# Will this change to a Trainium2 kernel pass its check?

The kernel runs 3 model parts in a row (siglip, confl, internlm) on the 8 cores of one Trainium2 chip. It is written with Tile and Bass and kept as a source tree under src/, which a build step joins into one file. The check builds it, runs it in the instruction-level simulator with the race detector on, and compares the outputs with a reference. The source before the change passes.

## The change

~~~diff
--- a/src/common/outputs.py
+++ b/src/common/outputs.py
@@ -8,6 +8,6 @@
     part = src.rearrange_multi_partition("(q i) w -> q i w", q=8)
     nc.gpsimd.remote_dma_broadcast_einops(every, part, remote_sem=sem, local_sem=s.sent, repeat="R q i w -> S (R i) q w")
 def store(eng, out, full):
-    view = lambda t: t.rearrange("(p r) c -> p (r c)", p=128)
+    view = lambda t: t.rearrange("(p r) c -> r p c", r=2)
     eng.dma_start(out=view(out), in_=view(full))
 
--- a/src/common/sems.py
+++ b/src/common/sems.py
@@ -1,5 +1,5 @@
 LOCAL = """zero up_pe up_act dn_pe dn_act dn_dve at_s at_m at_e at_p at_t
-at_c at_v at_x con_pool con_dve col_act fin fin1 fin2 res_in
+at_c at_v at_x con_pool con_dve col_act fin fin1 fin2 fin3 res_in
 vec_in2 vec_in3 n1_dve n1_pe n1_evd n1_act qk_pe qk_dve qk_act v_pe
 v_act v_dve res_pe res_act vec_in cst_dve vec_pe vec_dve rot_pe rot_dve
 rot_act tab_pe tab_dve tab_act glu_pe glu_act glu_dve cv_pe cv_dve cv_tr
--- a/src/internlm/scores.py
+++ b/src/internlm/scores.py
@@ -16,7 +16,6 @@
             x.then_inc(s.il_pe, 1)
         x = t.matmul(out[:, b, :], a["kTc"][:, b, :], a["qI"][:, b, :], start=b == 0, stop=b == B - 1, skip_group_check=True)
     x.then_inc(s.il_pe, 1)
-    hook()
     nc.scalar.wait_ge(s.il_pe, 6)
     nc.scalar.copy(a["sT"][:, :], ps).then_inc(s.il_act, 1)
     t.wait_ge(s.il_act, 1)
@@ -27,6 +26,7 @@
     for g in range(2):
         x = t.transpose(a.f32(3, 256)[:, g * 128 : g * 128 + 128], a["sT"][:, g * 128 : g * 128 + 128], a["ident32"][:, :])
     x.then_inc(s.il_pe, 1)
+    hook()
 def fresh(a):
     return a.bank[1][:, 256:258]
 def softmax(nc, a, s, gap):
--- a/src/schedule.py
+++ b/src/schedule.py
@@ -118,16 +118,21 @@
     warm(nc, a, 16, 0)
 def tail(nc, a, s, stream, ins, full):
     iplan.values(nc, a, stream, ins, 3)
-    outputs.send(nc, s, full[1], a["y1_1"][:, :], 1, s.yout1)
+    outputs.send(nc, s, full[2], a["y1_1"][:, :], 0, s.yout1)
     table(nc, a, ACT.Exp, 5)
     iqkv.project(nc, a, s, 6)
     iqkv.rotate(nc, a, s)
     scores.cached(nc, a, s, lambda: own.total(nc, a, s, 0, 5, 256))
     scores.softmax(nc, a, s, lambda: own.update(nc, a, s, 0, 5, 256, 0.5))
+    nc.sync.wait_ge(s.yout0, 16 * 8)
+    nc.sync.wait_ge(s.il_pe, 8)
+    nc.sync.nop().then_inc(s.fin, 1)
+    nc.scalar.wait_ge(s.yout1, 16 * 4)
+    nc.scalar.nop().then_inc(s.fin1, 1)
     own.average(nc, a, s, 0, 5)
     chain.final(nc, a, s, 0, 5)
     nc.gpsimd.wait_ge(s.y_dve, 4)
-    outputs.send(nc, s, full[1], a["y1_0"][:, :], 0, s.yout1)
+    outputs.send(nc, s, full[1], a["y1_0"][:, :], 0, s.yout0)
 def run(tc, ins, outs):
     nc = tc.nc
     ins = {n: t[(slice(None),) * len(t.shape)] for n, t in ins.items()}
@@ -136,8 +141,9 @@
         a.place(table)
     s, stream = Sems(tc), Stream(tc)
     vs, vc, vt = vectors.Vectors(), vectors.Columns(), vectors.Vectors()
-    full = [nc.dram_tensor(f"full{i}", list(o.shape), BF) for i, o in enumerate(outs[0:2])]
-    done = {(s.fin, 1): [full[0][:, :]], (s.fin1, 1): [full[1][:, :]], (s.fin2, 1): a.listed(None, range(8))}
+    rows = (outs[0], outs[1][0:256, :], outs[1][256:512, :])
+    full = [nc.dram_tensor(f"full{i}", list(o.shape), BF) for i, o in enumerate(rows)]
+    done = {(s.fin, 1): [full[0][:, :]], (s.fin1, 1): [full[2][:, :]], (s.fin3, 1): [full[1][:, :]], (s.fin2, 1): a.listed(None, range(8))}
     with tc.tile_critical(name="layers", done=done):
         prologue.first(nc, a, s, stream, ins, vs, vc, vt)
         prologue.later(nc, a, s, stream, ins)
@@ -147,13 +153,12 @@
         mix.project(nc, a, s, stream)
         mix.collect(nc, a, s)
         outputs.send_blocks(nc, s, a["y2all"][:, :, :], a["y2"][:, :], s.last)
-        for sem, fin in ((s.yout0, s.fin), (s.yout1, s.fin1)):
-            nc.sync.wait_ge(sem, 16 * 8)
-            nc.sync.nop().then_inc(fin, 1)
+        nc.scalar.wait_ge(s.yout0, 16 * 12)
+        nc.scalar.nop().then_inc(s.fin3, 1)
         nc.gpsimd.wait_ge(s.sent, 16 * (1 + 24 + 12 + 16 + 4 + 1))
         nc.gpsimd.wait_ge(s.last, 16)
         nc.gpsimd.nop().then_inc(s.fin2, 1)
-    for i in range(2):
-        outputs.store(nc.sync, outs[i], full[i])
+    for i in (0, 2, 1):
+        outputs.store(nc.sync, rows[i], full[i])
     nc.sync.dma_start(out=outs[2][:, :], in_=a["y2all"][:, :, :].rearrange("p q w -> p (q w)"))
 
~~~

## Review

The diff moves the sends of y1 and the waits on yout0 and yout1, so the counts on these semaphores decide much. Which lines in src/ send with outputs.send, wait on yout0 or yout1, or touch fin, fin1, fin2?

~~~text
$ grep -rnE 'yout[01]|outputs\.|s\.fin|fin[123]|\bfull\b|il_pe' src
src/schedule.py:20:def blocks(nc, a, s, stream, vs, vc, vt, full):
src/schedule.py:68:        outputs.send(nc, s, full[0], a[f"y0_{h}"][:, :], h, s.yout0)
src/schedule.py:119:def tail(nc, a, s, stream, ins, full):
src/schedule.py:121:    outputs.send(nc, s, full[1], a["y1_1"][:, :], 1, s.yout1)
src/schedule.py:130:    outputs.send(nc, s, full[1], a["y1_0"][:, :], 0, s.yout1)
src/schedule.py:139:    full = [nc.dram_tensor(f"full{i}", list(o.shape), BF) for i, o in enumerate(outs[0:2])]
src/schedule.py:140:    done = {(s.fin, 1): [full[0][:, :]], (s.fin1, 1): [full[1][:, :]], (s.fin2, 1): a.listed(None, range(8))}
src/schedule.py:144:        blocks(nc, a, s, stream, vs, vc, vt, full)
src/schedule.py:145:        tail(nc, a, s, stream, ins, full)
src/schedule.py:149:        outputs.send_blocks(nc, s, a["y2all"][:, :, :], a["y2"][:, :], s.last)
src/schedule.py:150:        for sem, fin in ((s.yout0, s.fin), (s.yout1, s.fin1)):
src/schedule.py:155:        nc.gpsimd.nop().then_inc(s.fin2, 1)
src/schedule.py:157:        outputs.store(nc.sync, outs[i], full[i])
src/internlm/mix.py:16:    x.then_inc(s.il_pe, 1)
src/internlm/mix.py:17:    nc.vector.wait_ge(s.il_pe, 10)
src/internlm/mix.py:27:        x.then_inc(s.il_pe, 1)
src/internlm/mix.py:29:        eng.wait_ge(s.il_pe, 11 + n)
src/internlm/mix.py:45:    x.then_inc(s.il_pe, 1)
src/internlm/mix.py:46:    nc.vector.wait_ge(s.il_pe, 15)
src/internlm/spread.py:17:    nc.tensor.matmul(a.f32(BANK, 1), a["gsum"][:, :], a["mv"][:, 1, 0:1], start=True, stop=True).then_inc(s.il_pe, 1)
src/internlm/spread.py:20:    v.wait_ge(s.il_pe, 1)
src/internlm/scores.py:16:            x.then_inc(s.il_pe, 1)
src/internlm/scores.py:18:    x.then_inc(s.il_pe, 1)
src/internlm/scores.py:20:    nc.scalar.wait_ge(s.il_pe, 6)
src/internlm/scores.py:23:    t.transpose(a.b16(6, B), a["vT"][:, :], a["ident"][:, :]).then_inc(s.il_pe, 1)
src/internlm/scores.py:24:    nc.scalar.wait_ge(s.il_pe, 7)
src/internlm/scores.py:29:    x.then_inc(s.il_pe, 1)
src/internlm/scores.py:35:    d.wait_ge(s.il_pe, 8)
src/internlm/scores.py:61:    x.then_inc(s.il_pe, 1)
src/internlm/scores.py:62:    d.wait_ge(s.il_pe, 9)
src/internlm/qkv.py:30:        m and x.then_inc(s.il_pe, 1)
src/internlm/qkv.py:31:    nc.scalar.wait_ge(s.il_pe, 4)
src/internlm/qkv.py:45:    v.wait_ge(s.il_pe, 2)
src/internlm/qkv.py:47:    v.wait_ge(s.il_pe, 3)
src/common/outputs.py:1:def send(nc, s, full, src, h, sem):
src/common/outputs.py:4:        out = full[256 * h : 256 * h + 256, w * g : w * g + w].rearrange("(u r i) w -> r u i w", u=2, r=8)
src/common/outputs.py:10:def store(eng, out, full):
src/common/outputs.py:12:    eng.dma_start(out=view(out), in_=view(full))
src/common/sems.py:2:at_c at_v at_x con_pool con_dve col_act fin fin1 fin2 res_in
src/common/sems.py:6:cv_act sent kt_pe kt_act il_pe il_dve il_act il_sq fold_dve il_fold
(43 lines in all)
~~~

The grep showed the y0 send at schedule.py:68, the y1 sends at 121 and 130, and row slices of full at outputs.py:4, so the yout0 count hangs on how often send increments. How many broadcasts does one send start, and what does each write and count?

~~~text
$ cat -n src/common/outputs.py | sed -n '1,14p'
1	def send(nc, s, full, src, h, sem):
2	    w = src.shape[1]
3	    for g in range(4):
4	        out = full[256 * h : 256 * h + 256, w * g : w * g + w].rearrange("(u r i) w -> r u i w", u=2, r=8)
5	        part = src[32 * g : 32 * g + 32, :].rearrange_multi_partition("(u i) w -> u i w", u=2)
6	        nc.gpsimd.remote_dma_broadcast_einops(out, part, remote_sem=sem, local_sem=s.sent, repeat="R u i w -> S R u i w")
7	def send_blocks(nc, s, every, src, sem):
8	    part = src.rearrange_multi_partition("(q i) w -> q i w", q=8)
9	    nc.gpsimd.remote_dma_broadcast_einops(every, part, remote_sem=sem, local_sem=s.sent, repeat="R q i w -> S (R i) q w")
10	def store(eng, out, full):
11	    view = lambda t: t.rearrange("(p r) c -> p (r c)", p=128)
12	    eng.dma_start(out=view(out), in_=view(full))
~~~

The grep put the sends and waits at schedule.py:68, 121, 130 and 150. What stands around line 68 on each engine, and how does the loop at 68 run?

~~~text
$ cat -n src/schedule.py | sed -n '1,80p'
1	from concourse import mybir
2	from src import prologue
3	from src.common import outputs, own, plan, vectors
4	from src.common.arena import Arena
5	from src.common.sems import Sems
6	from src.common.stream import Stream
7	from src.common.warm import table, warm
8	from src.confl import attn, chain, conv, ff, tables
9	from src.confl import plan as cplan
10	from src.confl import qkv as cqkv
11	from src.internlm import keys, mix, scores, spread
12	from src.internlm import plan as iplan
13	from src.internlm import qkv as iqkv
14	from src.siglip import attn as sattn
15	from src.siglip import chain as schain
16	from src.siglip import ff as sff
17	from src.siglip import start
18	ACT = mybir.ActivationFunctionType
19	BF = mybir.dt.bfloat16
20	def blocks(nc, a, s, stream, vs, vc, vt, full):
21	    S, C = (lambda n: a["vecS"][:, vs.col[n] :]), (lambda n: a["vecC"][:, vc.col[n] :])
22	    C1 = lambda n: C(n)[:, 0:1]
23	    key = lambda c: keys.chunk(nc, a, s, stream, c, (4, 7))
24	    got = lambda h, k, factor: chain.collect(nc, a, s, h, k, factor)
25	    take = lambda h: chain.handover(nc, a, s, h, 1, 288)
26	    go = lambda h, k, n: chain.settle(nc, a, s, h, k, n)
27	    out = lambda h, k: own.launch(nc, a, s, h, k, 256)
28	    def finish():
29	        vectors.keep(nc, a.f32(7, vs.w), a["vecS"][:, 0 : vs.w], (s.vec_pe, 2), s.vec_dve)
30	        for eng in (nc.scalar, nc.vector, nc.tensor):
31	            eng.wait_ge(s.vec_dve, 1)
32	    start.run(nc, a, s, stream, S("b_q"), finish)
33	    sattn.run(nc, a, s, stream)
34	    table(nc, a, ACT.Gelu_apprx_tanh, 0)
35	    schain.collect(nc, a, s, 0)
36	    schain.settle(nc, a, s, 0)
37	    own.launch(nc, a, s, 0, 0, 288)
38	    nc.tensor.wait_ge(s.at_x, 4)
39	    tables.norms(nc, a, s, stream)
40	    nc.vector.wait_ge(s.tab_act, 11)
41	    nc.tensor.wait_ge(s.tab_act, 11)
42	    prologue.columns(nc, a, s, vt, vc)
43	    schain.collect(nc, a, s, 1)
44	    up_bias = a["vecS"][:, vs.col["b_up"] : vs.col["b_up"] + 4], S("b_up_t")
45	    sff.up(nc, a, s, stream, 0, up_bias, {0: lambda: schain.settle(nc, a, s, 1), 1: lambda: own.launch(nc, a, s, 1, 0, 288)})
46	    tables.expand(nc, a, s, stream, a["taps"])
47	    cqkv.clear(nc, a, s)
48	    sff.down(nc, a, s, stream, 0, {})
49	    sff.up(nc, a, s, stream, 1, up_bias, {3: lambda: take(0), 4: lambda: go(0, 1, 0)})
50	    sff.down(nc, a, s, stream, 1, {1: lambda: out(0, 1)})
51	    table(nc, a, ACT.Silu, 1)
52	    tables.turn(nc, a, s)
53	    up1 = lambda h, hooks: ff.up(nc, a, s, stream, h, "f1", 10 + 4 * h, 2, C("b_f1up"), cplan.F1UP, hooks)
54	    down1 = lambda h, hooks: ff.down(nc, a, s, stream, h, "f1", 10 + 4 * h, (24 + 4 * h, 18 + 4 * h, 6), cplan.F1DOWN, hooks)
55	    up1(0, {2: lambda: take(1), 3: lambda: go(1, 1, 0)})
56	    down1(0, {0: lambda: out(1, 1)})
57	    nc.tensor.wait_ge(s.tab_dve, 3)
58	    key(0)
59	    up1(1, {1: lambda: got(0, 2, 0.5), 2: lambda: go(0, 2, 1), 3: lambda: own.launch(nc, a, s, 0, 2, 256, False)})
60	    down1(1, {})
61	    cqkv.project(nc, a, s, stream, 0, 3, (26, 6), C1, {1: lambda: got(1, 2, 0.5), 2: lambda: go(1, 2, 1)})
62	    out(1, 2)
63	    cqkv.rotate(nc, a, s, 0)
64	    cqkv.project(nc, a, s, stream, 1, 3, (26, 6), C1)
65	    table(nc, a, ACT.Exp, 2)
66	    cqkv.rotate(nc, a, s, 1)
67	    for h in range(2):
68	        outputs.send(nc, s, full[0], a[f"y0_{h}"][:, :], h, s.yout0)
69	    attn.run(nc, a, s, stream, 8, 4, (32, 26, 6))
70	    table(nc, a, ACT.Sigmoid, 3)
71	    for h in range(2):
72	        got(h, 3, 1.0)
73	        go(h, 3, 2)
74	        out(h, 3)
75	    key(1)
76	    nc.tensor.wait_ge(s.dn_act, 30)
77	    nc.tensor.wait_ge(s.dn_dve, 10)
78	    conv.glu(nc, a, s, stream, 0, 4, C1)
79	    key(2)
80	    conv.glu(nc, a, s, stream, 1, 4, C1)
~~~

Outputs.py:3-6 showed four broadcasts per send, and schedule.py:67-68 two y0 sends, so eight on yout0; the changed tail adds four from y1_0 to yout0. What does the rest of the schedule place between 68, the waits and the stores?

~~~text
$ cat -n src/schedule.py | sed -n '80,158p'
80	    conv.glu(nc, a, s, stream, 1, 4, C1)
81	    table(nc, a, ACT.Silu, 4)
82	    nc.tensor.wait_ge(s.kt_act, 6)
83	    conv.taps(nc, a, s)
84	    iqkv.angles(nc, a)
85	    for c in (3, 4):
86	        keys.chunk(nc, a, s, stream, c, (2, 3))
87	    conv.norm(nc, a, s, C1)
88	    nc.tensor.wait_ge(s.kt_act, 10)
89	    for j, h in enumerate((1, 0)):
90	        conv.project(nc, a, s, stream, h, (40 + 4 * j, 30 + 2 * j, 10 + 2 * j), {})
91	    nc.tensor.wait_ge(s.cv_dve, 4)
92	    for h in (1, 0):
93	        got(h, 4, 1.0)
94	        go(h, 4, 3)
95	        out(h, 4)
96	        key(6 - h)
97	    up2 = lambda j, h, hooks: ff.up(nc, a, s, stream, h, "f2", 18 + 4 * j, 5, C("b_f2up"), cplan.F2UP, hooks)
98	    down2 = lambda j, h, hooks, later=None: ff.down(nc, a, s, stream, h, "f2", 18 + 4 * j, (48 + 4 * j, 34 + 4 * j, 14), cplan.F2DOWN, hooks, later)
99	    for t in range(2):
100	        iqkv.fold(nc, a, s, stream, C(f"ilm_g{t}"), t)
101	    up2(0, 1, {})
102	    down2(0, 1, {})
103	    up2(1, 0, {3: lambda: got(1, 5, 0.5)})
104	    def last_norm():
105	        own.average(nc, a, s, 1, 5)
106	        chain.final(nc, a, s, 1, 5)
107	        spread.square(nc, a, s)
108	    def last_spread():
109	        spread.average(nc, a, s, 11)
110	        spread.normalize(nc, a, s)
111	    rest = []
112	    down2(1, 0, {0: last_norm, 2: last_spread}, rest)
113	    spread.launch(nc, a, s)
114	    nc.gpsimd.wait_ge(s.gat[1], 96)
115	    for send in rest:
116	        send()
117	    key(7)
118	    warm(nc, a, 16, 0)
119	def tail(nc, a, s, stream, ins, full):
120	    iplan.values(nc, a, stream, ins, 3)
121	    outputs.send(nc, s, full[1], a["y1_1"][:, :], 1, s.yout1)
122	    table(nc, a, ACT.Exp, 5)
123	    iqkv.project(nc, a, s, 6)
124	    iqkv.rotate(nc, a, s)
125	    scores.cached(nc, a, s, lambda: own.total(nc, a, s, 0, 5, 256))
126	    scores.softmax(nc, a, s, lambda: own.update(nc, a, s, 0, 5, 256, 0.5))
127	    own.average(nc, a, s, 0, 5)
128	    chain.final(nc, a, s, 0, 5)
129	    nc.gpsimd.wait_ge(s.y_dve, 4)
130	    outputs.send(nc, s, full[1], a["y1_0"][:, :], 0, s.yout1)
131	def run(tc, ins, outs):
132	    nc = tc.nc
133	    ins = {n: t[(slice(None),) * len(t.shape)] for n, t in ins.items()}
134	    a = Arena(nc, plan.SLAB)
135	    for table in plan.tables():
136	        a.place(table)
137	    s, stream = Sems(tc), Stream(tc)
138	    vs, vc, vt = vectors.Vectors(), vectors.Columns(), vectors.Vectors()
139	    full = [nc.dram_tensor(f"full{i}", list(o.shape), BF) for i, o in enumerate(outs[0:2])]
140	    done = {(s.fin, 1): [full[0][:, :]], (s.fin1, 1): [full[1][:, :]], (s.fin2, 1): a.listed(None, range(8))}
141	    with tc.tile_critical(name="layers", done=done):
142	        prologue.first(nc, a, s, stream, ins, vs, vc, vt)
143	        prologue.later(nc, a, s, stream, ins)
144	        blocks(nc, a, s, stream, vs, vc, vt, full)
145	        tail(nc, a, s, stream, ins, full)
146	        mix.values(nc, a, s, stream)
147	        mix.project(nc, a, s, stream)
148	        mix.collect(nc, a, s)
149	        outputs.send_blocks(nc, s, a["y2all"][:, :, :], a["y2"][:, :], s.last)
150	        for sem, fin in ((s.yout0, s.fin), (s.yout1, s.fin1)):
151	            nc.sync.wait_ge(sem, 16 * 8)
152	            nc.sync.nop().then_inc(fin, 1)
153	        nc.gpsimd.wait_ge(s.sent, 16 * (1 + 24 + 12 + 16 + 4 + 1))
154	        nc.gpsimd.wait_ge(s.last, 16)
155	        nc.gpsimd.nop().then_inc(s.fin2, 1)
156	    for i in range(2):
157	        outputs.store(nc.sync, outs[i], full[i])
158	    nc.sync.dma_start(out=outs[2][:, :], in_=a["y2all"][:, :, :].rearrange("p q w -> p (q w)"))
~~~

Schedule.py:68 puts the y0 sends on yout0 and the diff puts y1_0 there too and adds fin3. How does sems.py allocate fin3 and yout0, and are there clears or a group of remote semaphores?

~~~text
$ cat -n src/common/sems.py | sed -n '1,40p'
1	LOCAL = """zero up_pe up_act dn_pe dn_act dn_dve at_s at_m at_e at_p at_t
2	at_c at_v at_x con_pool con_dve col_act fin fin1 fin2 res_in
3	vec_in2 vec_in3 n1_dve n1_pe n1_evd n1_act qk_pe qk_dve qk_act v_pe
4	v_act v_dve res_pe res_act vec_in cst_dve vec_pe vec_dve rot_pe rot_dve
5	rot_act tab_pe tab_dve tab_act glu_pe glu_act glu_dve cv_pe cv_dve cv_tr
6	cv_act sent kt_pe kt_act il_pe il_dve il_act il_sq fold_dve il_fold
7	fold_pe fold_w fold_k hand_pe y_dve""".split()
8	HALVES = ["own_pe", "own_dve"]
9	REMOTE = ["gat0", "gat1", "sct00", "sct01", "sct10", "sct11", "conv", "yout0", "yout1", "last", "free"]
10	class Sems:
11	    def __init__(self, tc):
12	        for n in LOCAL:
13	            setattr(self, n, tc.alloc_semaphore(n))
14	        for n in HALVES:
15	            setattr(self, n, [tc.alloc_semaphore(f"{n}{h}") for h in range(2)])
16	        for n in REMOTE:
17	            setattr(self, n, tc.alloc_semaphore(n, fresh=True))
18	        self.gat, self.sct = (self.gat0, self.gat1), ((self.sct00, self.sct01), (self.sct10, self.sct11))
~~~

The diff moves hook() in scores.cached behind the transposes and adds sync wait il_pe 8. What engines and semaphores do cached and softmax use around the hook, and which banks do they write?

~~~text
$ cat -n src/internlm/scores.py | sed -n '1,64p'
1	from concourse import mybir
2	from src.internlm.config import B, SCALE
3	ALU = mybir.AluOpType
4	ACT = mybir.ActivationFunctionType
5	AX = mybir.AxisListType
6	LATE = 96
7	def cached(nc, a, s, hook):
8	    t, ps = nc.tensor, a.f32(2, 256)
9	    out = ps.rearrange("p (g b) -> p b g", g=2)
10	    t.wait_ge(s.il_dve, 2)
11	    for b in range(B):
12	        if b == LATE:
13	            t.wait_ge(s.il_dve, 3)
14	            for g in range(2):
15	                x = t.matmul(fresh(a)[:, g : g + 1], a["prod"][:, g * B : g * B + B], a["ones"][:, 0:1], start=True, stop=True, skip_group_check=True)
16	            x.then_inc(s.il_pe, 1)
17	        x = t.matmul(out[:, b, :], a["kTc"][:, b, :], a["qI"][:, b, :], start=b == 0, stop=b == B - 1, skip_group_check=True)
18	    x.then_inc(s.il_pe, 1)
19	    hook()
20	    nc.scalar.wait_ge(s.il_pe, 6)
21	    nc.scalar.copy(a["sT"][:, :], ps).then_inc(s.il_act, 1)
22	    t.wait_ge(s.il_act, 1)
23	    t.transpose(a.b16(6, B), a["vT"][:, :], a["ident"][:, :]).then_inc(s.il_pe, 1)
24	    nc.scalar.wait_ge(s.il_pe, 7)
25	    nc.scalar.copy(a["vN"][:, :], a.b16(6, B)).then_inc(s.il_act, 1)
26	    t.wait_ge(s.il_act, 2)
27	    for g in range(2):
28	        x = t.transpose(a.f32(3, 256)[:, g * 128 : g * 128 + 128], a["sT"][:, g * 128 : g * 128 + 128], a["ident32"][:, :])
29	    x.then_inc(s.il_pe, 1)
30	def fresh(a):
31	    return a.bank[1][:, 256:258]
32	def softmax(nc, a, s, gap):
33	    v, sc = a.f32(3, 256).rearrange("p (g s) -> p g s", g=2), nc.scalar
34	    d, m, sn, t = nc.vector, a["im"], fresh(a), a["isum"]
35	    d.wait_ge(s.il_pe, 8)
36	    d.tensor_reduce(m[:, 0:2], v, AX.X, ALU.max)
37	    d.drain()
38	    d.tensor_tensor(m[:, 0:2], m[:, 0:2], sn, ALU.max)
39	    d.drain()
40	    d.tensor_scalar(m[:, 2:4], m[:, 0:2], -SCALE, None, ALU.mult).then_inc(s.il_dve, 1)
41	    sc.wait_ge(s.il_dve, 4)
42	    for g in range(2):
43	        sc.activation(a["iP"][:, g, :], v[:, g, :], ACT.Exp, bias=m[:, 2 + g : 3 + g], scale=SCALE, accum_out=t[:, g : g + 1])
44	        x = sc.activation(t[:, 2 + g : 3 + g], sn[:, g : g + 1], ACT.Exp, bias=m[:, 2 + g : 3 + g], scale=SCALE)
45	    x.then_inc(s.il_act, 1)
46	    gap()
47	    d.wait_ge(s.il_act, 4)
48	    d.tensor_tensor(t[:, 4:6], t[:, 0:2], t[:, 2:4], ALU.add)
49	    d.drain()
50	    d.reciprocal(t[:, 6:8], t[:, 4:6])
51	    d.drain()
52	    for g in range(2):
53	        x = d.tensor_scalar(a["iPb"][:, g, :], a["iP"][:, g, :], t[:, 6 + g : 7 + g], None, ALU.mult)
54	    x.then_inc(s.il_dve, 1)
55	    for g in range(2):
56	        d.tensor_scalar(a["idiag"][:, g, :], a["ident"][:, :], t[:, 2 + g : 3 + g], t[:, 6 + g : 7 + g], ALU.mult, ALU.mult)
57	    nc.tensor.wait_ge(s.il_dve, 5)
58	    pt = a.b16(4, 256)
59	    for g in range(2):
60	        x = nc.tensor.transpose(pt[:, g * 128 : g * 128 + 128], a["iPb"][:, g, :], a["ident"][:, :])
61	    x.then_inc(s.il_pe, 1)
62	    d.wait_ge(s.il_pe, 9)
63	    d.tensor_copy(a["iPT"][:, :, :], pt.rearrange("p (g b) -> p b g", g=2)).then_inc(s.il_dve, 1)
~~~

The moved hook in scores.cached is own.total, and own.launch lies between the y0 sends and the y1_0 send. What do own.total, update and average wait on and write, and which exchange between cores do they finish?

~~~text
$ cat -n src/common/own.py | sed -n '1,70p'
1	from concourse import mybir
2	from src.common import exchange
3	from src.common.exchange import ARRIVE
4	from src.common.rsqrt import rsqrt
5	ALU = mybir.AluOpType
6	BANK = 5
7	def total(nc, a, s, h, k, W):
8	    t, ps, recv, sel = nc.tensor, a.f32(BANK + h, W), a[f"recv{h}"], a["sel"]
9	    t.wait_ge(s.own_dve[h], 2 * k)
10	    for u in range(2):
11	        t.wait_ge(s.sct[h][u], ARRIVE * (k + 1))
12	        for g in range(4):
13	            i = t.matmul(ps[32 * g : 32 * g + 32, :], sel[:, u, :], recv[:, u, g * W : g * W + W], start=u == 0, stop=u == 1, skip_group_check=True)
14	    i.then_inc(s.own_pe[h], 1)
15	def prepare(nc, a, h, bias, factor=1.0):
16	    x = a["xown"][:, h, 0 : bias.shape[1]]
17	    nc.vector.scalar_tensor_tensor(x, bias, factor, x, ALU.mult, ALU.add)
18	def update(nc, a, s, h, k, W, factor=1.0):
19	    v, x = nc.vector, a["xown"][:, h, 0:W]
20	    v.drain()
21	    v.wait_ge(s.own_pe[h], 2 * k + 1)
22	    v.scalar_tensor_tensor(x, a.f32(BANK + h, W), factor, x, ALU.mult, ALU.add)
23	    v.drain()
24	    rows(nc, a, s, h, W)
25	def rows(nc, a, s, h, W):
26	    v, st, mv = nc.vector, a["st"][:, h, :], a["mv"][:, h, :]
27	    v.bn_stats(st, a["xown"][:, h, 0:W])
28	    v.drain()
29	    v.bn_aggr(mv, st)
30	    v.drain()
31	    v.scalar_tensor_tensor(mv[:, 1:2], mv[:, 0:1], mv[:, 0:1], mv[:, 1:2], ALU.mult, ALU.add).then_inc(s.own_dve[h], 1)
32	def average(nc, a, s, h, k):
33	    nc.tensor.wait_ge(s.own_dve[h], 2 * k + 1)
34	    nc.tensor.matmul(a.f32(BANK + h, 2), a["gsum"][:, :], a["mv"][:, h, :], start=True, stop=True).then_inc(s.own_pe[h], 1)
35	def moments(nc, a, s, h, k, eps):
36	    v, ps, tot = nc.vector, a.f32(BANK + h, 2), a["tot"][:, h, :]
37	    v.wait_ge(s.own_pe[h], 2 * k + 2)
38	    v.tensor_scalar(tot[:, 1:2], ps[:, 1:2], eps, None, ALU.add)
39	    v.drain()
40	    v.scalar_tensor_tensor(tot[:, 2:3], ps[:, 0:1], ps[:, 0:1], tot[:, 1:2], ALU.mult, ALU.subtract)
41	    return ps[:, 0:1], rsqrt(v, tot[:, 2:3], a["nw"][:, h, :, 0:1])
42	def normalize(nc, a, s, h, k, W, eps, gain, bias):
43	    v, xn, tmp, K = nc.vector, a[f"xn{h}"][:, 0:W], a[f"tmp{h}"][:, 0:W], W // 32
44	    mean, r = moments(nc, a, s, h, k, eps)
45	    v.scalar_tensor_tensor(tmp, a["xown"][:, h, 0:W], mean, gain, ALU.subtract, ALU.mult)
46	    v.drain()
47	    v.scalar_tensor_tensor(xn, tmp, r, bias, ALU.mult, ALU.add)
48	    v.drain()
49	    v.transpose(a[f"hsend{h}"][:, 0:W].rearrange("p (c t) -> p c t", c=K), xn.rearrange("p (q c) -> p c q", c=K)).then_inc(s.own_dve[h], 1)
50	def launch(nc, a, s, h, k, W, hold=True):
51	    nc.gpsimd.wait_ge(s.own_dve[h], 2 * k + 2)
52	    exchange.gather(nc, s, a[f"hall{h}"][:, :, 0:W], a[f"hsend{h}"][:, 0:W], s.gat[h])
53	    if hold:
54	        nc.gpsimd.wait_ge(s.gat[h], ARRIVE * (k + 1))
~~~

Own.py:8-14 and 50-54 showed total waiting on sct and launch on gat; own.py:6-8 puts total for h = 0 in bank 5, apart from banks 1, 2, 3 and 6 in scores.py:8-33. Open hazards: mixed y0 and y1_0 counts on yout0, lost hook waits, blocked scalar or sync. Which docs lines define when a remote increment races a wait?

~~~text
$ grep -rnE 'semaphore race|[Ss]emaphore.{0,60}(race|ambig|unordered|mixed|different)|(in order|FIFO|in-order).{0,60}(queue|ring|DMA)|(queue|ring|DMA).{0,60}(in order|FIFO|in-order)|race detector' docs
(library or docs, not printed)
~~~

The search pointed to 05-dma-engines.md:425: even in one queue of one DMA engine, a later descriptor's completion does not promise that an earlier one has finished writing. So queue order likely does not order y0 before y1_0. Which waits in src/ on sent, gat, sct, free or last, or on yout0 before the tail, could order a core's y0 arrival ahead of another core's y1_0 send?

~~~text
$ grep -rnE 's\.(sent|free|last|gat|sct|yout0|conv)\b|ARRIVE|remote_sem|y1_0|y1_\{|y0_\{|y0_0' src
src/prologue.py:36:    nc.sync.wait_ge(s.gat[1], 48)
src/prologue.py:42:    nc.sync.wait_ge(s.conv, 16)
src/schedule.py:68:        outputs.send(nc, s, full[0], a[f"y0_{h}"][:, :], h, s.yout0)
src/schedule.py:114:    nc.gpsimd.wait_ge(s.gat[1], 96)
src/schedule.py:130:    outputs.send(nc, s, full[1], a["y1_0"][:, :], 0, s.yout1)
src/schedule.py:149:        outputs.send_blocks(nc, s, a["y2all"][:, :, :], a["y2"][:, :], s.last)
src/schedule.py:150:        for sem, fin in ((s.yout0, s.fin), (s.yout1, s.fin1)):
src/schedule.py:153:        nc.gpsimd.wait_ge(s.sent, 16 * (1 + 24 + 12 + 16 + 4 + 1))
src/schedule.py:154:        nc.gpsimd.wait_ge(s.last, 16)
src/internlm/mix.py:2:from src.common.exchange import ARRIVE
src/internlm/mix.py:34:    sem, rounds = ((s.sct[1][0], 7), (s.sct[1][1], 7), (s.conv, 2), (s.free, 2))[n]
src/internlm/mix.py:35:    return sem, ARRIVE * rounds
src/internlm/spread.py:29:    exchange.gather(nc, s, a["hall1"][:, :, 0:256], a["hsend1"][:, 0:256], s.gat[1])
src/internlm/qkv.py:3:from src.common.exchange import ARRIVE
src/internlm/qkv.py:25:    t.wait_ge(s.gat[1], ARRIVE * arrived)
src/common/outputs.py:6:        nc.gpsimd.remote_dma_broadcast_einops(out, part, remote_sem=sem, local_sem=s.sent, repeat="R u i w -> S R u i w")
src/common/outputs.py:9:    nc.gpsimd.remote_dma_broadcast_einops(every, part, remote_sem=sem, local_sem=s.sent, repeat="R q i w -> S (R i) q w")
src/common/mlp.py:3:from src.common.exchange import ARRIVE
src/common/mlp.py:7:    t.wait_ge(s.gat[h], ARRIVE * arrived)
src/common/mlp.py:48:    exchange.scatter(nc, s, a[f"recv{h}"][:, u : u + 1, 0:D], a[f"part{h}"][:, u : u + 1, 0:D], s.sct[h][u])
src/common/own.py:3:from src.common.exchange import ARRIVE
src/common/own.py:11:        t.wait_ge(s.sct[h][u], ARRIVE * (k + 1))
src/common/own.py:52:    exchange.gather(nc, s, a[f"hall{h}"][:, :, 0:W], a[f"hsend{h}"][:, 0:W], s.gat[h])
src/common/own.py:54:        nc.gpsimd.wait_ge(s.gat[h], ARRIVE * (k + 1))
src/common/exchange.py:1:ARRIVE = 16
src/common/exchange.py:3:    return nc.gpsimd.remote_dma_broadcast_einops(out, src, remote_sem=sem, local_sem=s.sent, repeat="R p f -> S p R f")
src/common/exchange.py:5:    return nc.gpsimd.remote_dma_broadcast_einops(out, src, remote_sem=sem, local_sem=s.sent, rearrange="R (S i) u f -> S (R i) u f")
src/common/exchange.py:7:    i = nc.gpsimd.remote_sem_update_broadcast(sem, s.sent, release=list(bufs))
src/common/exchange.py:8:    assert i.ins.remote_sem_inc() == ARRIVE, i.ins.remote_sem_inc()
src/confl/chain.py:8:    v, t, x, y, ps = nc.vector, nc.tensor, a["xown"][:, h, :], a[f"y0_{h}"], a.f32(own.BANK + h, Ws)
src/confl/chain.py:32:    v.scalar_tensor_tensor(a[f"y1_{h}"][:, :], tmp, r, bias, own.ALU.mult, own.ALU.add).then_inc(s.y_dve, 1)
src/confl/conv.py:3:from src.common.exchange import ARRIVE
src/confl/conv.py:14:    t.wait_ge(s.gat[h], ARRIVE * arrived)
src/confl/conv.py:42:    exchange.gather(nc, s, a["cstall"][:, :, :], mv[:, :, :].rearrange("p t z -> p (t z)"), s.conv)
src/confl/conv.py:45:    v.wait_ge(s.conv, ARRIVE)
src/confl/qkv.py:3:from src.common.exchange import ARRIVE
src/confl/qkv.py:12:    t.wait_ge(s.gat[h], ARRIVE * arrived)
src/siglip/attn.py:14:    exchange.credit(nc, s, s.free, *(a[n][:] for n in ("recv0", "recv1", "hall0", "hall1")))
src/siglip/attn.py:15:    nc.gpsimd.wait_ge(s.free, exchange.ARRIVE)
~~~

The list shows sent waited only at schedule.py:153 and yout0 only through schedule.py:150-151; exchange.py:1 sets ARRIVE to 16. How does the library define a race on a semaphore for remote increments, and does it take earlier remote transfers of one queue as ordered?

~~~text
$ grep -rnE '[Ss]emaphore_?[Rr]ace|SemRace|[Ss]emaphore.*(ambiguous|race)|remote.{0,60}(in order|FIFO|ordered|happens.before)|increment.{0,60}(not ordered|unordered|ambiguous)' lib/concourse
(library or docs, not printed)
~~~

The grep pointed to race_detector.pyi:42, where SemaphoreRace is a class; those lines did not show when it is raised or whether queue order counts. What do the stub's lines around 42 say of remote increments, wait counts and transfer order?

~~~text
$ cat -n lib/concourse/race_detector.pyi | sed -n '1,60p'
(library or docs, not printed)
~~~

The stub at race_detector.pyi:42 gave the class alone and did not show the rule. The earlier search pointed to docs/trainium-docs/engines/05-dma-engines.md:425. What do the lines around 425 promise about the end of an earlier write, and of its semaphore count, when a later transfer of the same queue has arrived?

~~~text
$ cat -n docs/trainium-docs/engines/05-dma-engines.md | sed -n '405,445p'
(library or docs, not printed)
~~~

The lines at 05-dma-engines.md:423-427 say that queue order does not prove an earlier write done; a completion wait is needed. The yout0 hazard stays open and weighs most. Bank hazards are answered as far as read, blocking ones stay open; the detector's exact rule was not shown. Does the changed kernel report a semaphore race?

## Verdict

1. The change gives y1_1 its own count on yout1, adds y1_0 to yout0 behind y0, moves own.total behind the transposes and alters the stores.
2. Before, yout0 carried the eight y0 broadcasts (schedule.py:67-68, outputs.py:3-6), and sync waited for their 16 * 8. Both y1 sends were on yout1, waited for at its total of 16 * 8. Neither wait could be met early.
3. Now sync waits for 16 * 8 on yout0 while its total is 16 * 12. Nothing makes a core's y1_0 send follow another core's sync wait or the arrival of all y0. The send waits for y_dve; sent is waited on only at schedule.py:153; the gat and sct waits at own.py:11 and 54 count other transfers. The DMA page says that, even in one queue of one DMA engine, a later descriptor's completion does not prove that an earlier one has finished writing. Increments of y1_0 can therefore stand in for missing y0 ones, and fin would release full[0] early. The il_pe wait on sync follows that wait and orders no remote send.
4. The yout1 wait for 16 * 4 equals the total of its one send. The later hook uses bank 5 (own.py:6-8), apart from banks 2, 3 and 6 in scores.py:8-28; il_dve and il_act waits remain there. Older readers of banks 3 and 6 were not all opened and stay open, as does stream loading behind sync; both likely harmless.
5. The mixed count weighs most: likely a semaphore race on yout0.

Forecast: semaphore race.

## The check

~~~text
tile_stack_siglip_confl_internlm.py: 41 modules, 1421 lines
E   concourse.bass_interp.WorkerRaceCondition: Worker process crashed during simulation: 1 (exit code 1), 2 (exit code 1), 3 (exit code 1), 4 (exit code 1), 5 (exit code 1), 6 (exit code 1), 7 (exit code 1), 8 (exit code 1)
E   Worker 1 raised bass_rust.SemaphoreRace: core 0 (I-3493) increments semaphore 179:yout0 from 128 to 130 and is ordered neither after SP (I-3470)'s wait for it >= 128 nor after core 0 (I-2091) (incremented it to 2), core 0 (I-2092) (incremented it to 4), core 0 (I-2093) (incremented it to 6), core 0 (I-2094) (incremented it to 8), core 0 (I-2095) (incremented it to 10), core 0 (I-2096) (incremented it to 12), core 0 (I-2097) (incremented it to 14), core 0 (I-2098) (incremented it to 16), core 3 (I-2091) (incremented it to 18), core 6 (I-2091) (incremented it to 20), core 2 (I-2091) (incremented it to 22), core 6 (I-2092) (incremented it to 24), core 2 (I-2092) (incremented it to 26), core 6 (I-2093) (incremented it to 28), core 3 (I-2092) (incremented it to 30), core 6 (I-2094) (incremented it to 32), core 3 (I-2093) (incremented it to 34), core 2 (I-2093) (incremented it to 36), core 3 (I-2094) (incremented it to 38), core 6 (I-2095) (incremented it to 40), core 2 (I-2094) (incremented it to 42), core 6 (I-2096) (incremented it to 44), core 2 (I-2095) (incremented it to 46), core
E   (The other workers' errors are in this exception's `raised`, and on stderr.)
1 failed
~~~

## Finding the cause

The check showed core 0's I-3493 taking yout0 from 128 to 130, ordered neither after the SP wait for 128 nor after y0 increments. A semaphore of its own for y1_0 would part the counts. What does fresh=True in alloc_semaphore require, and is there a limit on their number?

~~~text
$ grep -rnE 'def alloc_semaphore|fresh: bool|fresh=|out of semaphores|semaphore.{0,30}ran out' lib/concourse
(library or docs, not printed)
~~~

The grep pointed to lib/concourse/tile_rust.pyi:734-749, where fresh=True takes an id outside a poison set and a remaining count exists. What do these lines say of the supply of fresh ids, which a twelfth name in REMOTE would draw on?

~~~text
$ cat -n lib/concourse/tile_rust.pyi | sed -n '725,765p'
(library or docs, not printed)
~~~

The lines tile_rust.pyi:734-749 name fresh_semaphores_left() for the number of ids that fresh=True can still take; they did not show how many are left. A twelfth remote semaphore gives y1_0 its own count and leaves the early y0 wait in place. Does the check pass once yout0 carries the y0 broadcasts and yout2 carries y1_0?

The message names semaphore yout0: I-3493 of core 0, taking it from 128 to 130, is ordered neither after the SP wait for 128 nor after the y0 increments. Schedule.py:67-68 and outputs.py:3-6 start eight y0 broadcasts per core; at 2 per increment, 8 broadcasts from 8 cores make 128. The change moved the y1_0 send from yout1 to yout0, so I-3493 is likely one of its broadcasts. No wait on sent or on yout0 holds that send until the y0 transfers have arrived, and nothing orders it after another core's sync wait. A y1_0 increment can therefore stand in for a missing y0 increment, and fin could release full[0] before its data is complete.

~~~diff
--- a/src/common/sems.py
+++ b/src/common/sems.py
@@ -6,7 +6,7 @@
 cv_act sent kt_pe kt_act il_pe il_dve il_act il_sq fold_dve il_fold
 fold_pe fold_w fold_k hand_pe y_dve""".split()
 HALVES = ["own_pe", "own_dve"]
-REMOTE = ["gat0", "gat1", "sct00", "sct01", "sct10", "sct11", "conv", "yout0", "yout1", "last", "free"]
+REMOTE = ["gat0", "gat1", "sct00", "sct01", "sct10", "sct11", "conv", "yout0", "yout1", "yout2", "last", "free"]
 class Sems:
     def __init__(self, tc):
         for n in LOCAL:
--- a/src/schedule.py
+++ b/src/schedule.py
@@ -132,7 +132,7 @@
     own.average(nc, a, s, 0, 5)
     chain.final(nc, a, s, 0, 5)
     nc.gpsimd.wait_ge(s.y_dve, 4)
-    outputs.send(nc, s, full[1], a["y1_0"][:, :], 0, s.yout0)
+    outputs.send(nc, s, full[1], a["y1_0"][:, :], 0, s.yout2)
 def run(tc, ins, outs):
     nc = tc.nc
     ins = {n: t[(slice(None),) * len(t.shape)] for n, t in ins.items()}
@@ -153,7 +153,7 @@
         mix.project(nc, a, s, stream)
         mix.collect(nc, a, s)
         outputs.send_blocks(nc, s, a["y2all"][:, :, :], a["y2"][:, :], s.last)
-        nc.scalar.wait_ge(s.yout0, 16 * 12)
+        nc.scalar.wait_ge(s.yout2, 16 * 4)
         nc.scalar.nop().then_inc(s.fin3, 1)
         nc.gpsimd.wait_ge(s.sent, 16 * (1 + 24 + 12 + 16 + 4 + 1))
         nc.gpsimd.wait_ge(s.last, 16)
~~~

The check likely passes: yout0 ends at 16 * 8, yout1 and yout2 at 16 * 4 each, and each wait asks for the total of its semaphore. The remaining risk is the supply of fresh semaphore ids, which the lines read did not show; an exhausted pool would likely stop the build.

~~~text
tile_stack_siglip_confl_internlm.py: 41 modules, 1421 lines
Relative error of output 0 in the simulator: 3.649e-03
Relative error of output 1 in the simulator: 4.975e-03
Relative error of output 2 in the simulator: 6.490e-03
1 passed
~~~

The fix was run again with one part left out at a time (lines of the changed kernel):
- src/common/sems.py:9: needed; without it: E   AttributeError: 'common_sems__Sems' object has no attribute 'yout2'. Did you mean: 'yout0'?
- src/schedule.py:135: needed; without it: E   concourse.bass_interp.WorkerRaceCondition: Worker process crashed during simulation: 1 (exit code 1), 2 (exit code 1), 3 (exit code 1), 4 (exit code 1), 5 (exit code 1), 6 (exit code 1), 7 (exit c
- src/schedule.py:156: needed; without it: E   concourse.bass_interp.DeadlockException: Deadlock detected!

## Why

The change moved the y1_0 send in src/schedule.py from yout1 to yout0, which already counted the y0 broadcasts, while SP still waited for yout0 >= 128. The check raised SemaphoreRace: core 0's I-3493, taking yout0 from 128 to 130, was ordered neither after that wait nor after the earlier increments listed. A y1_0 increment could thus stand in for a missing y0 one. With y1_0 on yout2 and its wait at 16 * 4 the check passed; with only the send put back on yout0 it ended in WorkerRaceCondition again. The moved hook and the new store view stayed in the version that passed. In the source before the change and in the version that passed, each output wait asked for the full total of its yout semaphore; a yout0 wait for 128 under a total of 192 failed.

Read before the verdict: src/common/outputs.py:1-14, src/schedule.py:1-80, src/schedule.py:80-158, src/common/sems.py:1-40, src/internlm/scores.py:1-64, src/common/own.py:1-70, lib/concourse/race_detector.pyi:1-60, docs/trainium-docs/engines/05-dma-engines.md:405-445.
